# Will this change to a Trainium2 kernel pass its check?

The kernel runs 3 model parts in a row (pythia1b, helium, granmoe) on the 8 cores of one Trainium2 chip. It is written with Tile and Bass and kept as a source tree under src/, which a build step joins into one file. The check builds it, runs it in the instruction-level simulator with the race detector on, and compares the outputs with a reference. The source before the change passes.

## The change

~~~diff
--- a/src/common/arena.py
+++ b/src/common/arena.py
@@ -1,7 +1,7 @@
 from concourse import mybir
 from src.common.names import BF, F32
 REGIONS = {
-    "const": 2720,
+    "const": 2816,
     "late": 12288,
     "small": 12288,
     "mlp": 73728,
--- a/src/common/kernel.py
+++ b/src/common/kernel.py
@@ -1,3 +1,4 @@
+from src.common import setup
 from src.common.arena import Arena
 from src.common.banks import Banks
 from src.common.order import Count
@@ -9,9 +10,12 @@
         self.banks = Banks(tc.nc)
         self.pe, self.act, self.dve, self.pool = (Count(tc, n) for n in ("pe", "act", "dve", "pool"))
         self.stream = Stream(self)
-        self.counts = [self.pe, self.act, self.dve, self.pool, *self.stream.lanes]
+        self.small = [Count(tc, f"small{i}") for i in range(2)]
+        self.counts = [self.pe, self.act, self.dve, self.pool, *self.small, *self.stream.lanes]
         self.mark = {}
         self.section = None
+    def col(self, name, i):
+        return setup.column(self, name, i)
     def use(self, constant):
         if self.section is not None:
             self.section.constants[constant.name] = constant
--- a/src/common/setup.py
+++ b/src/common/setup.py
@@ -1,19 +1,27 @@
 from src.common import constants
 from src.common.names import BF, F32, P
-from src.common.vectors import Vectors
-def consts(k):
-    nc, place = k.nc, k.arena.place
+from src.common.vectors import FIRST, SECOND, Vectors
+def place(k):
+    place = k.arena.place
     k.ident = place("const", 0, "ident", [P, P], BF, (0, 10))
     k.ones = place("const", 256, "ones", [P, P], BF, (0, 10))
     k.mask = place("const", 512, "mask", [96, 192], BF, (0, 3))
     k.swap = place("const", 896, "swap", [64, 64], BF, (0, 2))
-    k.half = place("const", 1792, "minus_half", [P, 2], F32, (0, 10))
-    k.eps = place("const", 2272, "eps", [P, 1], F32, (0, 10))
+    k.eps = place("const", 2272, "eps", [P, 2], F32, (0, 10))
+    k.vectors = [Vectors(k, 1024, FIRST, "a"), Vectors(k, 2304, SECOND, "b")]
+def early(k):
+    nc = k.nc
     constants.identity(nc, k.ident[:])
-    nc.vector.memset(k.half[:], -0.5)
-    nc.vector.memset(k.eps[:], 1e-6)
+    nc.vector.memset(k.eps[:, 0:1], 1e-6)
+    nc.vector.memset(k.eps[:, 1:2], 1e-5)
     nc.vector.memset(k.ones[:], 1.0)
     constants.swap_matrix(nc, k.swap[:], 32)
     constants.causal_mask(nc, k.mask[:], 96)
-    k.vec = Vectors(k)
+def column(k, name, i):
+    v = k.vectors[0] if name in k.vectors[0].first else k.vectors[1]
+    at = v.first[name] + i
+    return k.use(v.cols)[:, at:at + 1]
+def columns(k, name, n):
+    v = k.vectors[0] if name in k.vectors[0].first else k.vectors[1]
+    return k.use(v.cols)[:, v.first[name]:v.first[name] + n]
 
--- a/src/common/stream.py
+++ b/src/common/stream.py
@@ -14,6 +14,10 @@
         self.last[i] = self.lanes[i].up(queue.dma_start(out=dst, in_=src), by=16)
         s.frees(self.last[i], tensor)
         return self.last[i]
+    def batch(self, s, count, loads, queue):
+        for _, dst, src in loads:
+            mark = count.up(queue.dma_start(out=dst, in_=src), by=16)
+        s.frees(mark, *(tensor for tensor, _, _ in loads))
     def run(self, s, loads):
         for tensor, dst, src in loads:
             self.load(s, tensor, dst, src)
--- a/src/common/vectors.py
+++ b/src/common/vectors.py
@@ -1,27 +1,28 @@
+from src.common import evacuate, transpose
 from src.common.names import BF, F32, P
-VECTORS = [("pythia1b_g_a", 16), ("pythia1b_b_a", 16), ("pythia1b_g_m", 16), ("pythia1b_b_m", 16), ("pythia1b_b_q", 2),
-           ("pythia1b_b_k", 2), ("pythia1b_b_v", 2), ("pythia1b_b_up", 8), ("pythia1b_b_o", 2), ("pythia1b_b_down", 2),
-           ("helium_g_m", 16), ("granmoe_g_a", 8)]
+FIRST = [("pythia1b_g_a", 16), ("pythia1b_b_a", 16), ("pythia1b_g_m", 16), ("pythia1b_b_m", 16)]
+SECOND = [("pythia1b_b_q", 2), ("pythia1b_b_k", 2), ("pythia1b_b_v", 2), ("pythia1b_b_up", 8), ("pythia1b_b_o", 2),
+          ("pythia1b_b_down", 2), ("helium_g_m", 16), ("granmoe_g_a", 8)]
 class Vectors:
-    def __init__(self, k):
-        self.k = k
+    def __init__(self, k, at, names, set_name):
         place = k.arena.place
-        self.rows = place("const", 1536, "rows", [P, P], BF, (0, 1))
-        self.cols = place("const", 1024, "cols", [P, P], F32, (0, 10))
-        self.first, at = {}, 0
-        for name, n in VECTORS:
-            self.first[name] = at
-            at += n
-    def load(self, k, queues):
-        k.nc.vector.memset(self.rows[:], 0.0)
-        for i, (name, n) in enumerate(VECTORS):
-            at = self.first[name]
-            queues[i % len(queues)].dma_start(out=self.rows[at:at + n, :], in_=k.ins[name][:].rearrange("(k p) -> k p", p=P))
-    def turn(self, k):
-        bank = k.banks.plain()
-        k.nc.tensor.transpose(bank.b[:, 0:P], self.rows[:], k.ident[:])
-        k.nc.vector.tensor_copy(out=self.cols[:], in_=bank.b[:, 0:P])
-    def col(self, name, i):
-        at = self.first[name] + i
-        return self.k.use(self.cols)[:, at:at + 1]
+        self.k, self.names = k, names
+        self.count = sum(n for _, n in names)
+        self.rows = place("const", at, "rows_" + set_name, [self.count, P], BF, (0, 1))
+        self.cols = place("const", at + 256, "cols_" + set_name, [P, self.count], F32, (0, 10))
+        self.first, row = {}, 0
+        for name, n in names:
+            self.first[name] = row
+            row += n
+    def loads(self):
+        rows = lambda name, n: self.rows[self.first[name]:self.first[name] + n, :]
+        return [(self.rows, rows(name, n), self.k.ins[name][:].rearrange("(k p) -> k p", p=P)) for name, n in self.names]
+    def turn(self, s):
+        k, n = self.k, self.count
+        bank = k.banks.next(s)
+        done = transpose.into(k, bank, [(bank.b[:, 0:n], self.rows[:])], n)
+        there = evacuate.copy(k, k.nc.vector, bank, done, self.cols[:], bank.b[:, 0:n])
+        s.frees(done, self.rows)
+        s.frees(there, self.cols)
+        return there
 
--- a/src/granmoe/load.py
+++ b/src/granmoe/load.py
@@ -2,6 +2,9 @@
 from src.granmoe.config import K, TILES
 def tiles(ap):
     return ap.rearrange("(k p) n -> p k n", p=P)
+def angles(k):
+    t = k.gr.angles
+    return [(t, t[:, i, :], k.ins[name][0:1, :].to_broadcast([P, 32])) for i, name in enumerate(("granmoe_cos", "granmoe_sin"))]
 def projections(k):
     p = k.gr
     return [(p.w_q, p.w_q[:], tiles(k.ins["granmoe_w_q"][:, :])),
--- a/src/granmoe/norm.py
+++ b/src/granmoe/norm.py
@@ -1,4 +1,4 @@
-from src.common import fold, rms
+from src.common import fold, rms, setup
 from src.common.names import ACT, ALU
 from src.common.order import wait
 from src.granmoe.config import EPS, K, ROWS
@@ -17,8 +17,7 @@
     bank.free = there = k.dve.up(nc.vector.tensor_copy(out=p.y1[:], in_=out))
     wait(nc.scalar, there)
     squared = k.act.up(nc.scalar.activation(out=p.sq[:], in_=p.y1[:], func=ACT.Square))
-    first = k.vec.first["granmoe_g_a"]
-    gain = k.use(k.vec.cols)[:, first:first + K].unsqueeze(2).to_broadcast([128, K, ROWS])
+    gain = setup.columns(k, "granmoe_g_a", K).unsqueeze(2).to_broadcast([128, K, ROWS])
     h = k.dve.up(nc.vector.tensor_tensor(out=p.h[:], in0=p.y1[:], in1=gain, op=ALU.mult), after=there)
     bank = k.banks.next(s)
     summed = rms.add_squares(k, bank.f[:, 0:ROWS], [p.sq[:, c, :] for c in range(K)], True, True, bank.free, squared)
--- a/src/granmoe/plan.py
+++ b/src/granmoe/plan.py
@@ -6,9 +6,9 @@
         self.w_q = a("tail", 0, "g_w_q", [P, K, P], BF, (0, 9))
         self.w_kv = a("tail", 2048, "g_w_kv", [P, K, P], BF, (0, 9))
         self.rot = a("tail", 4096, "g_rot", [P, 3, P], BF, (0, 9))
-        self.sel = a("att", 9984, "g_sel", [P, 2, P], BF, (0, 0))
-        self.swp = a("att", 10496, "g_swp", [P, 2, P], BF, (0, 0))
-        self.angles = a("att", 11008, "g_angles", [P, 2, 32], BF, (0, 0))
+        self.sel = a("att", 9984, "g_sel", [P, 2, P], BF, (0, 1))
+        self.swp = a("att", 10496, "g_swp", [P, 2, P], BF, (0, 1))
+        self.angles = a("att", 11008, "g_angles", [P, 2, 32], BF, (0, 1))
         self.w_o = a("mlp", 36864, "g_w_o", [P, 2, 1024], BF, (7, 9))
         self.keys = [a("hm", 3072 * j, f"g_keys{j}", [P, 24, 64], BF, (7, 8)) for j in range(3)]
         self.v = [a("att", 5376 + 3072 * j, f"g_v{j}", [P, 24, 64], BF, (5, 9)) for j in range(3)]
--- a/src/helium/norm.py
+++ b/src/helium/norm.py
@@ -6,7 +6,7 @@
     nc, p, marks = k.nc, k.he, []
     for j in range(2):
         for r in range(8):
-            marks.append(k.dve.up(nc.vector.tensor_scalar_mul(p.h[j][:, r, :], k.py.y[j][:, r, :], k.vec.col("helium_g_m", 2 * r + j))))
+            marks.append(k.dve.up(nc.vector.tensor_scalar_mul(p.h[j][:, r, :], k.py.y[j][:, r, :], k.col("helium_g_m", 2 * r + j))))
         s.frees(marks[-1], k.py.y[j])
     return marks
 def squares(k, s):
--- a/src/pythia1b/load.py
+++ b/src/pythia1b/load.py
@@ -1,23 +1,25 @@
 from concourse import bass
 from src.common.names import P
 from src.pythia1b.config import K
-def rows(k):
-    nc, p, x = k.nc, k.py, k.ins["pythia1b_x"]
-    for i, queue in ((0, nc.scalar), (1, nc.sync), (2, nc.scalar)):
-        queue.dma_start(out=p.x[i][:], in_=x[i * P:(i + 1) * P, :])
-def tables(k):
-    nc, p = k.nc, k.py
-    for t, name in zip(p.angles, ("pythia1b_cos", "pythia1b_sin")):
-        for h in range(2):
-            nc.scalar.dma_start(out=t[:, :, 32 * h:32 * h + 32], in_=k.ins[name][:, :].rearrange("(t p) n -> p t n", p=P))
-    nc.sync.dma_start(out=p.xc[:], in_=k.ins["pythia1b_x"][:, bass.ds(k.core * 256, 256)].rearrange("(t p) n -> p t n", p=P))
+def rows(k, s):
+    p, x = k.py, k.ins["pythia1b_x"]
+    for i in range(3):
+        for h, queue in enumerate((k.nc.scalar, k.nc.sync)):
+            cols = slice(1024 * h, 1024 * h + 1024)
+            k.stream.load(s, p.x[i], p.x[i][:, cols], x[i * P:(i + 1) * P, cols], queue)
+def angles(k):
+    names = zip(k.py.angles, ("pythia1b_cos", "pythia1b_sin"))
+    return [(t, t[:, :, 32 * h:32 * h + 32], k.ins[name][:, :].rearrange("(t p) n -> p t n", p=P)) for t, name in names for h in range(2)]
+def residual(k):
+    src = k.ins["pythia1b_x"][:, bass.ds(k.nc.sync.partition_id() * 256, 256)]
+    k.nc.sync.dma_start(out=k.py.xc[:], in_=src.rearrange("(t p) n -> p t n", p=P))
 def weights(k):
     p = k.py
     w = lambda n: k.ins["pythia1b_" + n]
     tiles = lambda ap: ap.rearrange("(k p) n -> p k n", p=P)
     loads = []
     for t, n in ((p.w_k, "w_k"), (p.w_q, "w_q"), (p.w_v, "w_v")):
-        loads += [(t, t[:, c:c + 4, :], tiles(w(n)[P * c:P * (c + 4), :])) for c in range(0, K, 4)]
+        loads += [(t, t[:, c:c + 8, :], tiles(w(n)[P * c:P * (c + 8), :])) for c in range(0, K, 8)]
     loads += [(t, t[:], tiles(w("w_up")[512 * i:512 * i + 512, :])) for i, t in enumerate(p.w_up)]
     loads += [(p.w_o, p.w_o[:], tiles(w("w_o")[:, :]))]
     loads += [(t, t[:], tiles(w("w_down")[256 * i:256 * i + 256, :])) for i, t in enumerate(p.w_down)]
--- a/src/pythia1b/mix.py
+++ b/src/pythia1b/mix.py
@@ -26,7 +26,7 @@
         bank = k.banks.next(s)
         pairs = [(p.v[0:n, j, m * P:(m + 1) * P], p.pt[half][0:n, j, :]) for j, n in key_tiles(half)]
         done = matmul.group(k, bank, bank.f[:, 0:HALF], pairs, k.mark["pt", half])
-        there = evacuate.add_column(k, nc.vector, bank, done, p.mix[half][:, m, :], bank.f[:, 0:HALF], k.vec.col("pythia1b_b_v", m))
+        there = evacuate.add_column(k, nc.vector, bank, done, p.mix[half][:, m, :], bank.f[:, 0:HALF], k.col("pythia1b_b_v", m))
     k.mark["mix", half] = there
     s.frees(there, p.mix[half])
     s.frees(done, p.v, p.pt[half])
--- a/src/pythia1b/norm.py
+++ b/src/pythia1b/norm.py
@@ -1,42 +1,54 @@
 from src.common import evacuate, transpose
 from src.common.names import ACT, ALU, P
 from src.common.order import Section, wait
-from src.pythia1b.config import EPS
-def statistics(k, i):
+def chunk(k, i, c):
+    k.mark["stats"] = k.dve.up(k.nc.vector.bn_stats(out=k.py.stats[:, i, c, :], in_=k.py.x[i][:, 512 * c:512 * c + 512]))
+def root(k, i):
     nc, p = k.nc, k.py
-    mv = lambda c: p.mv[:, i, c:c + 1]
-    for c in range(4):
-        m = k.dve.up(nc.vector.bn_stats(out=p.stats[:, i, c, :], in_=p.x[i][:, 512 * c:512 * c + 512]))
-    m = k.dve.up(nc.vector.bn_aggr(out=p.mv[:, i, 0:2], in_=p.stats[:, i]), after=m)
-    wait(nc.gpsimd, m)
-    m = k.pool.up(nc.gpsimd.tensor_scalar_add(mv(3), mv(1), EPS))
-    m = k.pool.up(nc.gpsimd.tensor_tensor(out=mv(2), in0=mv(3), in1=k.use(k.half)[:, 0:1], op=ALU.pow), after=m)
+    m = k.dve.up(nc.vector.bn_aggr(out=p.mv[:, i, 0:2], in_=p.stats[:, i]), after=k.mark["stats"])
+    wait(nc.scalar, m)
+    return k.act.up(nc.scalar.activation(out=p.mv[:, i, 2:3], in_=p.mv[:, i, 1:2], func=ACT.Sqrt, bias=k.use(k.eps)[:, 1:2], scale=1.0))
+def factors(k, i, m):
+    nc, p = k.nc, k.py
+    wait(nc.vector, m)
+    m = k.dve.up(nc.vector.reciprocal(out=p.mv[:, i, 3:4], in_=p.mv[:, i, 2:3]))
     if i == 2:
         return m
-    m = k.pool.up(nc.gpsimd.tensor_tensor(out=mv(4), in0=mv(0), in1=mv(2), op=ALU.mult), after=m)
-    return k.pool.up(nc.gpsimd.tensor_scalar_mul(mv(4), mv(4), -1.0), after=m)
+    return k.dve.up(nc.vector.scalar_tensor_tensor(out=p.mv[:, i, 4:5], in0=p.mv[:, i, 0:1], scalar=-1.0, in1=p.mv[:, i, 3:4], op0=ALU.mult, op1=ALU.mult), after=m)
+def scale_on_act(k, i, m):
+    nc, p = k.nc, k.py
+    wait(nc.scalar, m)
+    return k.act.up(nc.scalar.activation(out=p.x[i][:], in_=p.x[i][:], func=ACT.Identity, bias=p.mv[:, i, 4:5], scale=p.mv[:, i, 3:4]))
+def turn(k, s, i, h, m, reader):
+    nc, p = k.nc, k.py
+    bank = k.banks.next(s)
+    pairs = [(bank.b[:, c * P:(c + 1) * P], p.x[i][:, (8 * h + c) * P:(8 * h + c + 1) * P]) for c in range(8)]
+    done = transpose.into(k, bank, pairs, P, m)
+    evacuate.copy(k, reader, bank, done, p.xt[:, 8 * h:8 * h + 8, i * P:(i + 1) * P], bank.b.rearrange("p (c t) -> p c t", c=8))
+    s.frees(bank.free, p.xt)
+    s.frees(done, p.x[i])
 def emit(k):
     nc, p = k.nc, k.py
+    act, dve = nc.scalar, nc.vector
     with Section(k) as s:
+        for c in range(4):
+            chunk(k, 0, c)
+        roots = [root(k, 0)]
         scaled = []
-        for i in range(3):
-            m = statistics(k, i)
-            if i < 2:
-                wait(nc.scalar, m)
-                scaled.append(k.act.up(nc.scalar.activation(out=p.x[i][:], in_=p.x[i][:], func=ACT.Identity, bias=p.mv[:, i, 4:5], scale=p.mv[:, i, 2:3])))
-            else:
-                wait(nc.vector, m)
-                scaled.append(k.dve.up(nc.vector.tensor_scalar(out=p.x[i][:], in0=p.x[i][:], scalar1=p.mv[:, i, 0:1], scalar2=p.mv[:, i, 2:3], op0=ALU.subtract, op1=ALU.mult)))
-        readers = [nc.scalar, nc.scalar, nc.scalar, nc.vector, nc.vector, nc.scalar]
-        for i in range(3):
-            for h in range(2):
-                bank = k.banks.next(s)
-                pairs = [(bank.b[:, c * P:(c + 1) * P], p.x[i][:, (8 * h + c) * P:(8 * h + c + 1) * P]) for c in range(8)]
-                turned = transpose.into(k, bank, pairs, P, scaled[i])
-                evacuate.copy(k, readers[2 * i + h], bank, turned, p.xt[:, 8 * h:8 * h + 8, i * P:(i + 1) * P], bank.b.rearrange("p (c t) -> p c t", c=8))
-                s.frees(bank.free, p.xt)
-            s.frees(turned, p.x[i])
-        s.frees(scaled[2], p.stats)
+        for i in (1, 2):
+            for c in range(4):
+                chunk(k, i, c)
+                if c == 1:
+                    scaled.append(scale_on_act(k, i - 1, factors(k, i - 1, roots[-1])))
+            roots.append(root(k, i))
+            turn(k, s, i - 1, 0, scaled[i - 1], act)
+            if i == 2:
+                m = factors(k, 2, roots[2])
+                halves = [k.dve.up(dve.tensor_scalar(out=p.x[2][:, 1024 * h:1024 * h + 1024], in0=p.x[2][:, 1024 * h:1024 * h + 1024],
+                                                     scalar1=p.mv[:, 2, 0:1], scalar2=p.mv[:, 2, 3:4], op0=ALU.subtract, op1=ALU.mult), after=m) for h in range(2)]
+            turn(k, s, i - 1, 1, scaled[i - 1], (act, dve)[i - 1])
+        turn(k, s, 2, 0, halves[0], dve)
+        turn(k, s, 2, 1, halves[1], act)
+        s.frees(halves[1], p.stats, p.mv)
         s.frees(scaled[1], p.mv)
-        s.frees(scaled[2], p.mv)
 
--- a/src/pythia1b/plan.py
+++ b/src/pythia1b/plan.py
@@ -13,12 +13,12 @@
         self.w_o = a("mlp", 0, "w_o", [P, 2, 2048], BF, (0, 9))
         self.w_up = [a("mlp", 8192 * (1 + i), f"w_up{i}", [P, 4, 1024], BF, (0, 6)) for i in range(4)]
         self.w_down = [a("mlp", 8192 * (5 + i), f"w_down{i}", [P, 2, 2048], BF, (0, 9)) for i in range(4)]
-        self.stats = a("const", 1824, "stats", [P, 3, 4, 6], F32, (1, 1))
-        self.mv = a("const", 2112, "mv", [P, 3, 5], F32, (1, 1))
-        self.soft = a("const", 2176, "soft", [Q, 4, 4], F32, (3, 4))
-        self.bias = a("const", 2240, "bias_od", [P, 2], F32, (0, 10))
-        self.xc = a("att", 0, "xc", [P, 3, 256], BF, (0, 0))
-        self.angles = [a("att", 1536 + 384 * i, f"angles{i}", [P, 3, 64], BF, (0, 0)) for i in range(2)]
+        self.stats = a("att", 5376, "stats", [P, 3, 4, 6], F32, (1, 1))
+        self.mv = a("att", 5664, "mv", [P, 3, 5], F32, (1, 1))
+        self.soft = a("const", 1536, "soft", [Q, 4, 4], F32, (3, 4))
+        self.bias = a("const", 1600, "bias_od", [P, 2], F32, (0, 10))
+        self.xc = a("att", 0, "xc", [P, 3, 256], BF, (0, 3))
+        self.angles = [a("att", 1536 + 384 * i, f"angles{i}", [P, 3, 64], BF, (0, 1)) for i in range(2)]
         self.xct = a("att", 2304, "xct", [P, 2, ROWS], BF, (0, 10))
         self.cos = a("att", 3840, "cos", [64, ROWS], BF, (0, 2))
         self.sin = a("att", 4608, "sin", [64, ROWS], BF, (0, 2))
--- a/src/pythia1b/project.py
+++ b/src/pythia1b/project.py
@@ -1,11 +1,11 @@
 from src.common import evacuate, matmul
 from src.common.names import ALU, P
 from src.common.order import Section, wait
-from src.pythia1b import rotary
+from src.pythia1b import rotary, tables
 from src.pythia1b.config import K, ROWS, SCALE
 def affine(k, out, gain, bias, c):
     nc, p = k.nc, k.py
-    return k.dve.up(nc.vector.tensor_scalar(out=out[:, c, :], in0=p.xt[:, c, :], scalar1=k.vec.col(gain, c), scalar2=k.vec.col(bias, c), op0=ALU.mult, op1=ALU.add))
+    return k.dve.up(nc.vector.tensor_scalar(out=out[:, c, :], in0=p.xt[:, c, :], scalar1=k.col(gain, c), scalar2=k.col(bias, c), op0=ALU.mult, op1=ALU.add))
 def side(k, s, name, m, marks=None):
     nc, p = k.nc, k.py
     w, out = (p.w_k, p.k) if name == "k" else (p.w_q, p.q)
@@ -15,7 +15,7 @@
         wait(nc.tensor, marks and marks[c])
         inst = nc.tensor.matmul(bank.f[:, 0:ROWS], lhsT=w[:, c, m * P:(m + 1) * P], rhs=p.ha[:, c, :], start=c == 0, stop=c == K - 1)
     done = k.pe.up(inst)
-    column = k.vec.col("pythia1b_b_" + name, m)
+    column = k.col("pythia1b_b_" + name, m)
     if name == "k":
         evacuate.add_column(k, nc.scalar, bank, done, out[:, m, :], bank.f[:, 0:ROWS], column)
     else:
@@ -30,11 +30,16 @@
 def emit(k):
     p = k.py
     with Section(k) as s:
+        wait(k.nc.vector, k.vectors[0].turn(s))
         ready = [affine(k, p.ha, "pythia1b_g_a", "pythia1b_b_a", c) for c in range(K)]
+        there = k.vectors[1].turn(s)
+        wait(k.nc.vector, there)
+        wait(k.nc.scalar, there)
         for c in range(K):
             hm = affine(k, p.hm, "pythia1b_g_m", "pythia1b_b_m", c)
         _, k0 = side(k, s, "k", 0, ready)
         done_k, k1 = side(k, s, "k", 1)
+        wait(k.nc.vector, tables.angles(k, s))
         _, q0 = side(k, s, "q", 0)
         turned_k = rotary.turn(k, s, p.k, k0)
         done_q, q1 = side(k, s, "q", 1)
--- a/src/pythia1b/tables.py
+++ b/src/pythia1b/tables.py
@@ -1,17 +1,25 @@
-from src.common.names import P
+from src.common import evacuate, transpose
+from src.common.names import ALU, P
 from src.pythia1b.config import ROWS
-def emit(k):
+def angles(k, s):
+    p = k.py
+    for table, t in zip(p.angles, (p.cos, p.sin)):
+        bank = k.banks.next(s)
+        pairs = [(bank.b[0:64, i * P:(i + 1) * P], table[:, i, :]) for i in range(3)]
+        done = transpose.into(k, bank, pairs, P)
+        there = evacuate.copy(k, k.nc.vector, bank, done, t[:], bank.b[0:64, 0:ROWS])
+        s.frees(done, table)
+        s.frees(there, t)
+    return there
+def residual(k, s):
     nc, p = k.nc, k.py
     for j in range(2):
-        bank = k.banks.plain()
-        for i in range(3):
-            nc.tensor.transpose(bank.b[:, i * P:(i + 1) * P], p.xc[:, i, j * P:(j + 1) * P], k.ident[:])
-        nc.vector.tensor_copy(out=p.xct[:, j, :], in_=bank.b[:, 0:ROWS])
-    for table, t in zip(p.angles, (p.cos, p.sin)):
-        bank = k.banks.plain()
-        for i in range(3):
-            nc.tensor.transpose(bank.b[0:64, i * P:(i + 1) * P], table[:, i, :], k.ident[:])
-        nc.vector.tensor_copy(out=t[:], in_=bank.b[0:64, 0:ROWS])
-    for j in range(2):
-        nc.vector.tensor_add(out=p.bias[:, j:j + 1], in0=k.vec.col("pythia1b_b_o", j), in1=k.vec.col("pythia1b_b_down", j))
+        bank = k.banks.next(s)
+        pairs = [(bank.b[:, i * P:(i + 1) * P], p.xc[:, i, j * P:(j + 1) * P]) for i in range(3)]
+        done = transpose.into(k, bank, pairs, P)
+        there = evacuate.copy(k, nc.vector, bank, done, p.xct[:, j, :], bank.b[:, 0:ROWS])
+        s.frees(done, p.xc)
+        s.frees(there, p.xct)
+        there = k.dve.up(nc.vector.tensor_tensor(out=p.bias[:, j:j + 1], in0=k.col("pythia1b_b_o", j), in1=k.col("pythia1b_b_down", j), op=ALU.add))
+        s.frees(there, p.bias)
 
--- a/src/pythia1b/up.py
+++ b/src/pythia1b/up.py
@@ -8,7 +8,7 @@
     pairs = [(p.w_up[c // 4][:, c % 4, f * P:(f + 1) * P], p.hm[:, c, columns(half)]) for c in range(K)]
     done = matmul.group(k, bank, bank.f[:, 0:HALF], pairs)
     wait(nc.scalar, done)
-    bank.free = k.act.up(nc.scalar.activation(out=p.hid[half][f][:], in_=bank.f[:, 0:HALF], func=ACT.Gelu_apprx_tanh, bias=k.vec.col("pythia1b_b_up", f), scale=1.0))
+    bank.free = k.act.up(nc.scalar.activation(out=p.hid[half][f][:], in_=bank.f[:, 0:HALF], func=ACT.Gelu_apprx_tanh, bias=k.col("pythia1b_b_up", f), scale=1.0))
     k.mark["hid", half, f] = bank.free
     s.frees(bank.free, p.hid[half][f])
     s.frees(done, p.hm, *p.w_up)
--- a/src/schedule.py
+++ b/src/schedule.py
@@ -13,7 +13,7 @@
 EVEN, ODD = range(0, 16, 2), range(1, 16, 2)
 def run(tc, ins, outs):
     k = Kernel(tc, ins, outs)
-    k.core = k.nc.partition_id()
+    setup.place(k)
     k.py, k.he, k.gr = PythiaPlan(k), HeliumPlan(k), GranmoePlan(k)
     targets = [*k.py.recv[LATE], *k.py.recv[EARLY], *k.py.y, k.he.recv, k.he.last_recv, k.gr.recv, *k.py.dram, k.he.dram]
     with tc.manual_schedule():
@@ -27,25 +27,25 @@
         k.x.close()
     k.arena.close()
 def first_rows(k):
-    load.rows(k)
-    setup.consts(k)
-    k.vec.load(k, [k.nc.scalar, k.nc.sync])
-    load.tables(k)
-    k.nc.scalar.dma_start(out=k.gr.angles[:, 0, :], in_=k.ins["granmoe_cos"][0:1, :].to_broadcast([128, 32]))
-    k.nc.scalar.dma_start(out=k.gr.angles[:, 1, :], in_=k.ins["granmoe_sin"][0:1, :].to_broadcast([128, 32]))
+    weights = load.weights(k)
     with Section(k) as s:
-        k.stream.run(s, load.weights(k))
+        load.rows(k, s)
+        k.stream.batch(s, k.small[0], k.vectors[0].loads(), k.nc.scalar)
+        k.stream.run(s, weights[:2])
+        k.stream.batch(s, k.small[1], k.vectors[1].loads() + load.angles(k) + granmoe_load.angles(k), k.nc.sync)
+        k.stream.run(s, weights[2:])
         k.stream.run(s, granmoe_load.projections(k))
-    k.vec.turn(k)
-    tables.emit(k)
+    load.residual(k)
+    setup.early(k)
+    norm.emit(k)
     rotation.emit(k)
-    norm.emit(k)
     project.emit(k)
 def attention_and_late_rows(k):
     p = k.py
     with Section(k) as s:
         k.stream.run(s, helium_load.gate_up(k))
         scores.emit(k, s)
+        tables.residual(k, s)
         up.tiles(k, s, LATE, (0, 1))
         mix.turn(k, s, LATE)
         up.tiles(k, s, LATE, (2,))
~~~

## Review

The change moves the row, vector and angle loads, the vector turns and the table transposes into sections with counts; by its imports, src/common/order.py holds Section and Count. The question is how a Section records frees and constants, and how Count raises and waits.

~~~text
$ cat -n src/common/order.py | sed -n '1,52p'
1	class Count:
2	    def __init__(self, tc, name):
3	        self.name, self.sem = name, tc.alloc_semaphore(name)
4	        self.n = 0
5	        self.entry = 0
6	        self.seen = {}
7	    def up(self, inst, after=None, by=1):
8	        if after is not None and after[1] > after[0].entry:
9	            inst.wait_op(after[0].sem, after[1] - after[0].entry, "sem-ge")
10	        inst.then_inc(self.sem, by)
11	        self.n += by
12	        return self, self.n
13	def wait(engine, *marks):
14	    for mark in marks:
15	        if mark is None:
16	            continue
17	        count, value = mark
18	        if value > count.entry and value > count.seen.get(engine, 0):
19	            engine.wait_ge(count.sem, value - count.entry)
20	            count.seen[engine] = value
21	class Section:
22	    def __init__(self, k):
23	        self.k, self.done, self.last, self.constants = k, {}, {}, {}
24	    def __enter__(self):
25	        for count in self.k.counts:
26	            count.entry = count.n
27	            count.seen = {}
28	        self.guard = self.k.tc.tile_critical(done=self.done)
29	        self.guard.__enter__()
30	        self.banks = {}
31	        self.k.section = self
32	        return self
33	    def frees(self, mark, *tensors):
34	        count, value = mark
35	        assert value > count.entry, "a mark from before this section"
36	        for t in tensors:
37	            before = self.last.get((t.name, count.name))
38	            self.last[t.name, count.name] = (count, max(value, before[1] if before else 0), t)
39	    def __exit__(self, *exc):
40	        if exc[0] is None:
41	            for bank in self.banks.values():
42	                if bank.free is not None and bank.free[1] > bank.free[0].entry:
43	                    self.frees(bank.free, bank.tensor)
44	            for count, value, t in self.last.values():
45	                self.done.setdefault((count.sem, value - count.entry), []).append(t[:])
46	            for count in self.k.counts:
47	                if count.n > count.entry:
48	                    self.done.setdefault((count.sem, count.n - count.entry), [])
49	            if self.done:
50	                self.done[next(iter(self.done))].extend(t[:] for t in self.constants.values())
51	            self.k.section = None
52	        return self.guard.__exit__(*exc)
~~~

Those lines showed that a Section hands each tensor's last marks to tile_critical and appends constants to the first done entry only. The change grows the const region in src/common/arena.py to 2816. The question is how place treats offset, shape and the stage pair, and what it refuses.

~~~text
$ cat -n src/common/arena.py | sed -n '1,38p'
1	from concourse import mybir
2	from src.common.names import BF, F32
3	REGIONS = {
4	    "const": 2720,
5	    "late": 12288,
6	    "small": 12288,
7	    "mlp": 73728,
8	    "early": 61440,
9	    "hm": 12288,
10	    "att": 14592,
11	    "hid": 6144,
12	    "part": 12288,
13	    "tail": 4864,
14	}
15	class Arena:
16	    def __init__(self, nc):
17	        self.nc = nc
18	        self.base, at = (nc.sbuf_base + 31) // 32 * 32, 0
19	        self.guard = nc.sbuf_tensor("arena", [128, sum(REGIONS.values())], mybir.dt.uint8)
20	        self.guard.__enter__()
21	        self.start = {}
22	        for name, size in REGIONS.items():
23	            self.start[name] = at
24	            at += size
25	        self.placed = []
26	    def close(self):
27	        self.guard.__exit__(None, None, None)
28	    def place(self, region, at, name, shape, dtype, phases):
29	        size = {BF: 2, F32: 4}[dtype]
30	        for n in shape[1:]:
31	            size *= n
32	        assert at % 32 == 0 and at + size <= REGIONS[region], (name, at, size, REGIONS[region])
33	        lo = self.start[region] + at
34	        for other, a, b, life in self.placed:
35	            if lo < b and a < lo + size:
36	                assert phases[0] > life[1] or life[0] > phases[1], f"{name} {phases} meets {other} {life}"
37	        self.placed.append((name, lo, lo + size, phases))
38	        return self.nc.alloc_sbuf_tensor_at(name, shape, dtype, offset=self.base + lo)
~~~

The arena lines showed that place asserts disjoint phases for placements that share bytes. The change replaces banks.plain by banks.next in vectors and tables; it calls transpose.into without a mark there, and evacuate.copy with the returned mark. The question is what transpose.into waits for before writing the bank and what it increments.

~~~text
$ cat -n src/common/transpose.py | sed -n '1,7p'
1	from src.common.order import wait
2	def into(k, bank, pairs, rows, *marks):
3	    nc = k.nc
4	    wait(nc.tensor, bank.free, *marks)
5	    for out, in_ in pairs:
6	        inst = nc.tensor.transpose(out, in_, k.use(k.ident)[0:rows, 0:rows])
7	    return k.pe.up(inst)
~~~

The change uses evacuate.copy on vector and scalar for xt, cols, cos, sin and xct. The question is which count each engine raises, what the copy waits for, and what it returns.

~~~text
$ cat -n src/common/evacuate.py | sed -n '1,20p'
1	from src.common.names import ACT, ALU
2	from src.common.order import wait
3	def copy(k, engine, bank, ready, out, in_):
4	    wait(engine, ready)
5	    if engine is k.nc.scalar:
6	        bank.free = k.act.up(engine.copy(out=out, in_=in_))
7	    else:
8	        bank.free = k.dve.up(engine.tensor_copy(out=out, in_=in_))
9	    return bank.free
10	def add_column(k, engine, bank, ready, out, in_, column):
11	    wait(engine, ready)
12	    if engine is k.nc.scalar:
13	        bank.free = k.act.up(engine.activation(out=out, in_=in_, func=ACT.Identity, bias=column, scale=1.0))
14	    else:
15	        bank.free = k.dve.up(engine.tensor_scalar_add(out, in_, column))
16	    return bank.free
17	def add_then_scale(k, bank, ready, out, in_, column, factor):
18	    wait(k.nc.vector, ready)
19	    bank.free = k.dve.up(k.nc.vector.tensor_scalar(out=out, in0=in_, scalar1=column, scalar2=factor, op0=ALU.add, op1=ALU.mult))
20	    return bank.free
~~~

The change moves stats and mv into the att region at 5376 and 5664 and lengthens xc and angles. The question is who else lies in att, hm and const in the pythia1b plan and in which phases.

~~~text
$ cat -n src/pythia1b/plan.py | sed -n '1,39p'
1	from src.common.names import BF, F32, P
2	from src.pythia1b.config import FF_TILES, HALF, K, Q, ROWS
3	class Plan:
4	    def __init__(self, k):
5	        a = k.arena.place
6	        self.w_k = a("early", 0, "w_k", [P, K, 256], BF, (0, 2))
7	        self.w_q = a("early", 8192, "w_q", [P, K, 256], BF, (0, 2))
8	        self.w_v = a("early", 16384, "w_v", [P, K, 256], BF, (0, 2))
9	        self.x = [a("early", 24576 + 4096 * i, f"x{i}", [P, 2048], BF, (0, 1)) for i in range(3)]
10	        self.xt = a("early", 36864, "xt", [P, K, ROWS], BF, (1, 2))
11	        self.ha = a("early", 49152, "ha", [P, K, ROWS], BF, (1, 2))
12	        self.hm = a("hm", 0, "hm", [P, K, ROWS], BF, (1, 6))
13	        self.w_o = a("mlp", 0, "w_o", [P, 2, 2048], BF, (0, 9))
14	        self.w_up = [a("mlp", 8192 * (1 + i), f"w_up{i}", [P, 4, 1024], BF, (0, 6)) for i in range(4)]
15	        self.w_down = [a("mlp", 8192 * (5 + i), f"w_down{i}", [P, 2, 2048], BF, (0, 9)) for i in range(4)]
16	        self.stats = a("const", 1824, "stats", [P, 3, 4, 6], F32, (1, 1))
17	        self.mv = a("const", 2112, "mv", [P, 3, 5], F32, (1, 1))
18	        self.soft = a("const", 2176, "soft", [Q, 4, 4], F32, (3, 4))
19	        self.bias = a("const", 2240, "bias_od", [P, 2], F32, (0, 10))
20	        self.xc = a("att", 0, "xc", [P, 3, 256], BF, (0, 0))
21	        self.angles = [a("att", 1536 + 384 * i, f"angles{i}", [P, 3, 64], BF, (0, 0)) for i in range(2)]
22	        self.xct = a("att", 2304, "xct", [P, 2, ROWS], BF, (0, 10))
23	        self.cos = a("att", 3840, "cos", [64, ROWS], BF, (0, 2))
24	        self.sin = a("att", 4608, "sin", [64, ROWS], BF, (0, 2))
25	        self.k = a("att", 5376, "k", [P, 2, ROWS], BF, (2, 4))
26	        self.q = a("att", 6912, "q", [P, 2, ROWS], BF, (2, 4))
27	        self.v = a("att", 8448, "v", [P, 3, 256], BF, (2, 4))
28	        self.turn = a("att", 9984, "turn", [64, 2, ROWS], F32, (2, 2))
29	        self.p = [a("att", 9984 + 768 * i, f"p{i}", [Q, ROWS], BF, (3, 4)) for i in range(4)]
30	        self.pt = [a("att", 3840, "pt_early", [P, 2, HALF], BF, (4, 4)), a("att", 13056, "pt_late", [P, 3, HALF], BF, (4, 4))]
31	        self.mix = [a("att", 0, "mix_early", [P, 2, HALF], BF, (4, 9)), a("att", 4608, "mix_late", [P, 2, HALF], BF, (4, 5))]
32	        self.hid = [[a("hid", 3072 * (1 - h) + 384 * f, f"hid{h}{f}", [P, HALF], BF, (4, 5) if h else (6, 9)) for f in range(FF_TILES)] for h in range(2)]
33	        self.part = [[a("part", 3072 * j, f"part{h}{j}", [P, 8, HALF], BF, (5, 6) if h else (9, 10)) for j in range(2)] for h in range(2)]
34	        self.recv = [None, [a("late", 3072 * j, f"recv1{j}", [P, 8, HALF], BF, (0, 6)) for j in range(2)]]
35	        self.recv[0] = [a("early", 8192 + 3072 * j, f"recv0{j}", [P, 8, HALF], BF, (9, 10)) for j in range(2)]
36	        self.y = [a("late", 6144 + 3072 * j, f"y{j}", [P, 8, HALF], BF, (0, 9)) for j in range(2)]
37	        self.own = [[a("small", 6144 + 768 * (1 - h) + 384 * j, f"own{h}{j}", [P, HALF], BF, (5, 10)) for j in range(2)] for h in range(2)]
38	        self.rows = [a("small", 8448 + 1024 * (1 - h), f"rows{h}", [Q, 2, 256], BF, (6, 10)) for h in range(2)]
39	        self.dram = [k.nc.dram_tensor(f"y0_rows{h}", [Q, 2, 2048], BF) for h in range(2)]
~~~

The plan lines put k at att 5376 in phases (2, 4) over the moved stats, and mix_early at att 0 over xc, so both overlaps depend on section entry and engine order. The region sizes printed earlier now total 212736 bytes per partition (212640 before plus 96). The question is what SBUF capacity and reservation the docs give.

~~~text
$ grep -rnE 'sbuf_base|sbuf_end|sbuf_top|SBUF_(SIZE|BYTES|CAP|PARTITION)|sbuf_(size|bytes|limit|capacity)|208 ?K|212992|212,992|KiB per partition|K(i)?B (of SBUF|per partition)' docs
(library or docs, not printed)
~~~

The second open hazard is section entry and exit. The question is what the docs say on tile_critical's done argument and entry waits.

~~~text
$ grep -rnE 'tile_critical|done=' docs
(library or docs, not printed)
~~~

The docs searches pointed to 02-tile.md lines 118 to 160 for critical sections and to 01-sbuf.md line 22 for about 208 KiB usable. The question is what done guarantees at entry and exit.

~~~text
$ cat -n docs/trainium-docs/programming-models/02-tile.md | sed -n '116,178p'
(library or docs, not printed)
~~~

Line 154 of 02-tile.md, among the rules for a section with done=, says that two tensors which alloc_sbuf_tensor_at placed on shared bytes under different names count as aliases, and that at the edges of a body Tile orders accesses to them like overlapping accesses to one tensor. The project section now has cos and sin written in the section itself and waited for on the vector engine. The question is which engines read cos, sin and swap in rotary.turn and what they wait for.

~~~text
$ cat -n src/pythia1b/rotary.py | sed -n '1,14p'
1	from src.common import matmul
2	from src.common.names import ALU
3	from src.common.order import wait
4	from src.pythia1b.config import ROWS
5	def turn(k, s, t, there):
6	    nc, p = k.nc, k.py
7	    bank = k.banks.next(s)
8	    swapped = matmul.group(k, bank, bank.f[0:64, 0:ROWS], [(k.swap[:], t[0:64, 0, :])], there)
9	    wait(nc.vector, there, k.mark.get("turned"))
10	    a = k.dve.up(nc.vector.tensor_tensor(out=p.turn[:, 0, :], in0=t[0:64, 0, :], in1=p.cos[:], op=ALU.mult))
11	    wait(nc.vector, swapped)
12	    bank.free = k.dve.up(nc.vector.tensor_tensor(out=p.turn[:, 1, :], in0=bank.f[0:64, 0:ROWS], in1=p.sin[:], op=ALU.mult))
13	    k.mark["turned"] = k.dve.up(nc.vector.tensor_tensor(out=t[0:64, 0, :], in0=p.turn[:, 0, :], in1=p.turn[:, 1, :], op=ALU.add), after=bank.free)
14	    return k.mark["turned"]
~~~

The mix_early tile at att 0 overlaps xc, and pt_early at 3840 overlaps the cos tile of this change. The question is which engines write mix and pt, and after which waits, in the attention section.

~~~text
$ cat -n src/pythia1b/mix.py | sed -n '1,32p'
1	from src.common import evacuate, matmul, transpose
2	from src.common.names import P
3	from src.common.order import wait
4	from src.pythia1b.config import HALF, HEAD_TILES, LATE, Q, key_tiles
5	def turn(k, s, half):
6	    nc, p = k.nc, k.py
7	    bank = k.banks.next(s)
8	    pairs = []
9	    for h in range(2):
10	        for j, n in key_tiles(half):
11	            at = (3 * h + j) * Q
12	            pairs.append((bank.b[0:n, at:at + Q], p.p[2 * half + h][:, P * j:P * j + n]))
13	    done = transpose.into(k, bank, pairs, Q, k.mark["p", 2 * half], k.mark["p", 2 * half + 1])
14	    src = bank.b[:, 0:6 * Q].rearrange("p (h j q) -> p j h q", h=2, j=3)
15	    dst = p.pt[half][:].rearrange("p j (h q) -> p j h q", h=2)
16	    if half == LATE:
17	        there = evacuate.copy(k, nc.vector, bank, done, dst, src)
18	    else:
19	        for j, n in key_tiles(half):
20	            there = evacuate.copy(k, nc.vector, bank, done, dst[0:n, j], src[0:n, j])
21	    s.frees(done, p.p[2 * half], p.p[2 * half + 1])
22	    k.mark["pt", half] = there
23	def values(k, s, half):
24	    nc, p = k.nc, k.py
25	    for m in range(HEAD_TILES):
26	        bank = k.banks.next(s)
27	        pairs = [(p.v[0:n, j, m * P:(m + 1) * P], p.pt[half][0:n, j, :]) for j, n in key_tiles(half)]
28	        done = matmul.group(k, bank, bank.f[:, 0:HALF], pairs, k.mark["pt", half])
29	        there = evacuate.add_column(k, nc.vector, bank, done, p.mix[half][:, m, :], bank.f[:, 0:HALF], k.vec.col("pythia1b_b_v", m))
30	    k.mark["mix", half] = there
31	    s.frees(there, p.mix[half])
32	    s.frees(done, p.v, p.pt[half])
~~~

01-sbuf.md line 22 gives about 208 KiB usable against an arena total of 212736 bytes, which leaves little room if the figure is exactly 212992. The question is which exact reserve and usable size 01-sbuf.md names.

~~~text
$ grep -rnE '208|usable|reserve|212[0-9]{3}|sbuf_top' docs/trainium-docs/memories/01-sbuf.md
(library or docs, not printed)
~~~

01-sbuf.md lines 287 and 288 give 97 and 32 bytes of reserve under about 207.87 KiB usable. The question is the exact terms of that size table.

~~~text
$ cat -n docs/trainium-docs/memories/01-sbuf.md | sed -n '278,292p'
(library or docs, not printed)
~~~

The size table gives 224 KiB less 16 KiB, 97 and 32 bytes, so 212863 usable bytes against 212736. No hazard fires on the lines read; helium's load targets and src/build.py were not read. The question is whether the check passes the changed kernel.

## Verdict

1. The change moves the row, vector and angle loads, vector turns and table transposes into sections, replaces Pool's norm arithmetic with a scalar square root and vector arithmetic, and delays residual work.
2. Memory: arena.py line 36 rejects phase overlaps of placements that share bytes. cols_b ends at 2304+256+168=2728, below 2816; stats and mv end at 5724 over k, phases (1,1) against (2,4). The arena needs 212736 of 212863 bytes; base alignment likely fits.
3. xc and mix_early share att 0 inside one section. add_column on vector waits for a PE mark later than the residual transposes, so the overwrite is ordered.
4. Stats over k: norm frees both tiles, and by 02-tile.md lines 153 and 154 Tile orders, at the edges of a section with done=, tensors that alloc_sbuf_tensor_at placed on shared bytes under different names.
5. Counts: small0 reaches 4*16=64 and small1 (8+4+2)*16=224; each is released at its total.
6. Banks: evacuate sets bank.free; into waits for it.
7. Body order: bn_aggr waits for the last chunk, Sqrt for bn_aggr, reciprocal for Sqrt, scaling for the factors. Vector and scalar wait for cols_b; rotary reads cos and sin on vector after the angles wait.
8. Queues: the norm's interleaving has no cycle, and residual's DMA follows the first loads on sync.
9. Largest risk is an unordered in-section access; none was found. Helium's load targets and build.py stayed unread, so those remain open, weighed small.

Forecast: passes.

## The check

~~~text
tile_stack_pythia1b_helium_granmoe.py: 48 modules, 1227 lines
Relative error of output 0 in the simulator: 4.121e-03
Relative error of output 1 in the simulator: 4.894e-03
Relative error of output 2 in the simulator: 4.996e-03
1 passed
~~~

## What the pass rests on

The check passed with relative errors of 4.121e-03, 4.894e-03 and 4.996e-03, so the forecast held, though that does not show why. In project.py the scalar engine waits for cols_b before side reads its bias column. The question is whether that wait alone orders the vector copy against the scalar read.

The scalar wait in project.emit guards cols_b, written by the vector copy in vectors[1].turn and read by add_column on scalar for pythia1b_b_k. The matmuls of side "k" 0 wait for the ready marks, whose vector instructions precede that copy, so the PE mark that scalar awaits covers both transposes but not the copy. Inside a section, Tile does not order the body's instructions against each other (02-tile.md line 118). Without the wait the scalar read and the vector write of cols_b have no order, and the race detector should report a data race.

~~~diff
--- a/src/pythia1b/project.py
+++ b/src/pythia1b/project.py
@@ -34,7 +34,6 @@
         ready = [affine(k, p.ha, "pythia1b_g_a", "pythia1b_b_a", c) for c in range(K)]
         there = k.vectors[1].turn(s)
         wait(k.nc.vector, there)
-        wait(k.nc.scalar, there)
         for c in range(K):
             hm = affine(k, p.hm, "pythia1b_g_m", "pythia1b_b_m", c)
         _, k0 = side(k, s, "k", 0, ready)
~~~

A data race: the race detector should name cols_b, with the vector copy as writer and the scalar activation of the k projection as reader.

~~~text
tile_stack_pythia1b_helium_granmoe.py: 48 modules, 1226 lines
E   concourse.bass_interp.WorkerRaceCondition: Worker process crashed during simulation: 1 (exit code 1), 2 (exit code 1), 3 (exit code 1), 4 (exit code 1), 5 (exit code 1), 6 (exit code 1), 7 (exit code 1), 8 (exit code 1)
E   Worker 1 raised bass_rust.RaceCondition: Single-core race (core 0)
E   READ(timed_kernel/cols_b_102) without proper synchronization with prior op WRITE(timed_kernel/cols_b_102) which is DVE instruction #50, but this READ is only synchronized with DVE instructions through #49.
E   Prior Instruction I-528 : DVE TensorCopy wait:S[pe]>=8 out=[dt.float32@timed_kernel/cols_b_102_set:[[42, 128], [1, 42]]] in=[dt.bfloat16@bank7_set:[[1024, 128], [1, 42]]]  update:S[dve]++1 layer=timed_kernel
E   Current Instruction I-579 : ACT Activation wait:S[act]>=9 out=[dt.bfloat16@timed_kernel/k_131_set:[[768, 128], [1, 384]]] in=[dt.float32@bank0_set:[[512, 128], [1, 384]], dt.float32@timed_kernel/cols_b_102_set+2:[[42, 128], [1, 1]], 1, 0] func=ActivationFunctionType.Identity  update:S[act]++1 layer=timed_kernel
E   Prior WRITE AP: PhysicalAccessPattern(ap=[[42, 128], [1, 42]], offset=0, dtype=dt.float32, dynamic_ap_info=None, memref='timed_kernel/cols_b_102', memsetref='timed_kernel/cols_b_102_set', shape_register=None, bass_ap=None)
E   Current READ AP: PhysicalAccessPattern(ap=[[42, 128], [1, 1]], offset=2, dtype=dt.float32, dynamic_ap_info=None, memref='timed_kernel/cols_b_102', memsetref='timed_kernel/cols_b_102_set', shape_register=None, bass_ap=None)
E   Shadow view of prior WRITE:303
E   Shadow view of current READ:315
E   Prior Instruction Traceback:
E     File "test_sim_stack_pythia1b_helium_granmoe.py", line 1161, in test_tile_stack_pythia1b_helium_granmoe
E       _rtest()
E     File "test_sim_stack_pythia1b_helium_granmoe.py", line 867, in test_tile_stack_pythia1b_helium_granmoe
E       _ret = tile_stack_pythia1b_helium_granmoe_kernel(tc, ins, outs)
E     File "src/main.py:15, in tile_stack_pythia1b_helium_granmoe_kernel
E       schedule__run(tc, ins, outs)
E     File "src/schedule.py:21, in schedule__run
E       schedule__first_rows(k)
E     File "src/schedule.py:42, in schedule__first_rows
E       pythia1b_project__emit(k)
E     File "src/pythia1b/project.py:35, in pythia1b_project__emit
E       there = k.vectors[1].turn(s)
E     File "src/common/vectors.py:24, in turn
E       there = common_evacuate__copy(k, k.nc.vector, bank, done, self.cols[:], bank.b[:, 0:n])
E     File "src/common/evacuate.py:8, in common_evacuate__copy
E       bank.free = k.dve.up(engine.tensor_copy(out=out, in_=in_))
E   Current Instruction Traceback:
E     File "test_sim_stack_pythia1b_helium_granmoe.py", line 1161, in test_tile_stack_pythia1b_helium_granmoe
E       _rtest()
E     File "test_sim_stack_pythia1b_helium_granmoe.py", line 867, in test_tile_stack_pythia1b_helium_granmoe
E       _ret = tile_stack_pythia1b_helium_granmoe_kernel(tc, ins, outs)
E     File "src/main.py:15, in tile_stack_pythia1b_helium_granmoe_kernel
E       schedule__run(tc, ins, outs)
E     File "src/schedule.py:21, in schedule__run
E       schedule__first_rows(k)
E     File "src/schedule.py:42, in schedule__first_rows
E       pythia1b_project__emit(k)
E     File "src/pythia1b/project.py:39, in pythia1b_project__emit
E       _, k0 = pythia1b_project__side(k, s, "k", 0, ready)
E     File "src/pythia1b/project.py:20, in pythia1b_project__side
...
E     File "src/common/evacuate.py:13, in common_evacuate__add_column
E       bank.free = k.act.up(engine.activation(out=out, in_=in_, func=common_names__ACT.Identity, bias=column, scale=1.0))
E   caused by RuntimeError: in instruction I-579: OpDebugInfo(OpDebugInfoData { op_name: None, tensorizer_id: None, filename: Some("tile_stack_pythia1b_helium_granmoe.py"), lineno: Some(184), bass_funcname: Some("common_evacuate__add_column"), kernel_name: Some("test_tile_stack_pythia1b_helium_granmoe:timed_kernel"), 
E   (The other workers' errors are in this exception's `raised`, and on stderr.)
1 failed
~~~

## Why

In src/pythia1b/project.py, k.vectors[1].turn makes the vector engine copy a bank into cols_b, and side "k" then reads a cols_b column on the scalar engine in the same section. The line wait(k.nc.scalar, there) orders that read after the copy. With that one line removed, the run failed with RaceCondition on cols_b: the scalar read was synchronized with vector instructions through #49, while the copy was #50. The matmul mark that scalar also awaits did not cover the copy. Neither run isolates the change's other parts, such as the memory moves, load batches and norm order.

In these runs, a scalar read of a tile that vector had copied in the same section held when scalar waited for the copy's mark, and failed when its remaining synchronization reached vector work just up to the instruction before the copy.

Read before the verdict: src/common/order.py:1-52, src/common/arena.py:1-38, src/common/transpose.py:1-7, src/common/evacuate.py:1-20, src/pythia1b/plan.py:1-39, docs/trainium-docs/programming-models/02-tile.md:116-178, src/pythia1b/rotary.py:1-14, src/pythia1b/mix.py:1-32, docs/trainium-docs/memories/01-sbuf.md:278-292.
